# Will this change to a Trainium2 kernel pass its check?

The kernel runs 3 model parts in a row (gemma, jetmoe, whisper) on the 8 cores of one Trainium2 chip. It is written with Tile and Bass and kept as a source tree under src/, which a build step joins into one file. The check builds it, runs it in the instruction-level simulator with the race detector on, and compares the outputs with a reference. The source before the change passes.

## The change

~~~diff
--- a/src/common/stream.py
+++ b/src/common/stream.py
@@ -1,5 +1,6 @@
 from src.common.arena import width
 SEMAPHORES = 12
+PACKET = 13000
 class Stream:
     def __init__(self, tc, arena, span):
         self.tc, self.nc, self.arena = tc, tc.nc, arena
@@ -29,9 +30,21 @@
         t = self._next(name, shape, dtype)
         sem = self.sems[self.turn % len(self.sems)]
         self.turn += 1
-        with self.tc.tile_critical(name="stream", done={(sem, 16 * len(sources)): [t]}):
+        done = {}
+        with self.tc.tile_critical(name="stream", done=done):
+            n = 0
             for s in sources:
-                out, in_ = s if isinstance(s, tuple) else (lambda t: t[: shape[0]], s)
-                self.nc.sync.dma_start(out=out(t), in_=in_).then_inc(sem, 16)
+                out, in_ = (s[0](t), s[1]) if isinstance(s, tuple) else (t[: shape[0]], s)
+                for a, b in self._pieces(in_, dtype):
+                    self.nc.sync.dma_start(out=out[:, a:b], in_=in_[:, a:b]).then_inc(sem, 16)
+                    n += 1
+            done[(sem, 16 * n)] = [t]
         return t
+    @staticmethod
+    def _pieces(source, dtype):
+        rows = source.shape[1]
+        if len(source.shape) < 3:
+            return [(0, rows)]
+        step = max(1, PACKET // (8 * source.shape[2] * width(dtype)))
+        return [(a, min(a + step, rows)) for a in range(0, rows, step)]
 
--- a/src/gemma/attention.py
+++ b/src/gemma/attention.py
@@ -9,23 +9,26 @@
     nc.vector.memset(m[:, 128:256], 0.0)
     nc.vector.tensor_scalar(m[:, 256:384], c.ramp[:, 0:128], c.row[:, 0:1], HIDE, ALU.is_gt, ALU.mult)
     return m
-def weights(k, qT, kT, m, i):
-    nc = k.nc
-    first = max(0, i - 2)
-    n = (i - first + 1) * 128
-    ps = k.acc([128, 384])
-    k.matmuls(ps[:, 0:n], ((qT[:, e, i * 128 : (i + 1) * 128], kT[:, e, first * 128 : (i + 1) * 128]) for e in range(2)))
-    th = k.place("g_th", [128, 384], F32, at=1536 * (i % 2))
-    nc.scalar.activation(th[:, 0:n], ps[:, 0:n], ACT.Tanh, scale=0.0625 / CAP)
-    st = k.place("g_soft", [128, 4], F32, at=32 * i)
-    nc.vector.tensor_tensor(th[:, 0:n], th[:, 0:n], m[:, 384 - n : 384], ALU.add)
-    nc.vector.reduce_max(st[:, 0:1], th[:, 0:n], axis=k.X)
-    nc.vector.tensor_scalar(st[:, 1:2], st[:, 0:1], -CAP, None, ALU.mult)
-    p = k.place("g_p", [128, 384], BF16, at=768 * i)
-    nc.scalar.activation(p[:, 0:n], th[:, 0:n], ACT.Exp, scale=CAP, bias=st[:, 1:2], accum_out=st[:, 2:3])
-    nc.vector.reciprocal(st[:, 3:4], st[:, 2:3])
-    nc.vector.tensor_scalar(p[:, 0:n], p[:, 0:n], st[:, 3:4], None, ALU.mult)
-    return p
+def weights(k, qT, kT, m, blocks):
+    nc, todo = k.nc, []
+    for i in blocks:
+        first = max(0, i - 2)
+        n = (i - first + 1) * 128
+        ps = k.acc([128, 384])
+        k.matmuls(ps[:, 0:n], ((qT[:, e, i * 128 : (i + 1) * 128], kT[:, e, first * 128 : (i + 1) * 128]) for e in range(2)))
+        th = k.place("g_th", [128, 384], F32, at=1536 * (i % 2))
+        nc.scalar.activation(th[:, 0:n], ps[:, 0:n], ACT.Tanh, scale=0.0625 / CAP)
+        p = k.place("g_p", [128, 384], BF16, at=768 * i)
+        todo.append((th[:, 0:n], m[:, 384 - n : 384], p[:, 0:n], k.place("g_soft", [128, 4], F32, at=32 * i)))
+    for th, mask_, p, st in todo:
+        nc.vector.tensor_tensor(th, th, mask_, ALU.add)
+        nc.vector.reduce_max(st[:, 0:1], th, axis=k.X)
+        nc.vector.tensor_scalar(st[:, 1:2], st[:, 0:1], -CAP, None, ALU.mult)
+        nc.scalar.activation(p, th, ACT.Exp, scale=CAP, bias=st[:, 1:2], accum_out=st[:, 2:3])
+    for th, mask_, p, st in todo:
+        nc.vector.reciprocal(st[:, 3:4], st[:, 2:3])
+        nc.vector.tensor_scalar(p, p, st[:, 3:4], None, ALU.mult)
+    return {i: one[2] for i, one in zip(blocks, todo)}
 def mix(k, p, v, rs, i, mixT):
     first = max(0, i - 2)
     nb = i - first + 1
--- a/src/gemma/front.py
+++ b/src/gemma/front.py
@@ -13,12 +13,13 @@
         self.x.append(self.k.stream.load("x", [128, D], BF16, self.k.ins["gemma_x"][i * 128 : (i + 1) * 128, :]))
     def room(self):
         self.xT = [self.k.stream.room("xT", [128, KT, 256], BF16) for _ in range(2)]
-    def stats(self):
+    def squares(self, i):
         k = self.k
         junk = k.place("g_junk", [128, D], BF16)
-        for i in range(TT):
-            k.nc.scalar.activation(junk[:], self.x[i][:], ACT.Square, accum_out=self.sums[:, i : i + 1])
-        rstd(k.nc, self.rs, self.sums[:, 0:TT], D, EPS)
+        k.nc.scalar.activation(junk[:], self.x[i][:], ACT.Square, accum_out=self.sums[:, i : i + 1])
+    def scales(self, g):
+        at = slice(2 * g, 2 * g + 2)
+        rstd(self.k.nc, self.rs[:, at], self.sums[:, at], D, EPS)
     def transpose(self, i, cols):
         k, at = self.k, slice(i % 2 * 128, i % 2 * 128 + 128)
         for g in range(0, KT, 6):
--- a/src/gemma/layer.py
+++ b/src/gemma/layer.py
@@ -2,7 +2,7 @@
 from src.common.order import Event
 from src.gemma import attention, ffn, front, qkv, stages
 from src.gemma.config import BLOCKS, D, FT, KT, TT
-SCATTERED, GATHERED = 9000, 9000
+SCATTERED, GATHERED = 8000, 6000
 class Gemma:
     def __init__(self, k):
         self.k = k
@@ -33,15 +33,11 @@
     def prepare(self):
         self.cols = front.columns(self.k, self.gains)
         self.mask = attention.mask(self.k)
-        self.front.stats()
     def load_ffn(self):
         self.blocks, self.down = ffn.load_hidden(self.k), ffn.load_down(self.k)
-    def attend(self, round1):
+    def attend(self, round1, meanwhile):
         k, f = self.k, self.front
         p = {}
-        def tile(i):
-            yield from f.transpose(i, self.cols)
-            yield from qkv.values(k, self.wv, f.xT[i // 2], i, self.v)
         def group(g):
             for w, out in ((self.wk, self.kT), (self.wq, self.qT)):
                 yield from qkv.rotated(k, w, f.xT[g], self.tabs, g, out)
@@ -51,21 +47,29 @@
             yield from ffn.to_rows(k, self.mixT, lambda f, n: self.wo[:, f, n : n + ffn.CHUNK], i, self.send[i], range(D))
             landed = round1.scatter(self.recv[i][:], self.send[i][:])
             k.line.spawn(self.middle(i, landed, round1), rank=1, delay=SCATTERED)
-        yield from qkv.fill(k, self.tabs, f.rs)
-        yield from tile(0)
-        yield from tile(1)
+        for i in (0, 1):
+            f.squares(i)
+            yield from f.transpose(i, self.cols)
+        f.scales(0)
+        for i in (0, 1):
+            yield from qkv.values(k, self.wv, f.xT[0], i, self.v)
+        yield from qkv.fill(k, self.tabs, f.rs, 0)
         yield from group(0)
-        for i in (0, 1):
-            p[i] = attention.weights(k, self.qT, self.kT, self.mask, i)
-            yield 300
-        yield from tile(2)
-        yield from tile(3)
+        for i in (2, 3):
+            f.squares(i)
+            yield from f.transpose(i, self.cols)
+        p.update(attention.weights(k, self.qT, self.kT, self.mask, (0, 1)))
+        yield 600
+        for i in (2, 3):
+            yield from qkv.values(k, self.wv, f.xT[1], i, self.v)
+        f.scales(1)
         yield from rows_out(0)
         yield from rows_out(1)
+        yield from qkv.fill(k, self.tabs, f.rs, 1)
         yield from group(1)
-        for i in (2, 3):
-            p[i] = attention.weights(k, self.qT, self.kT, self.mask, i)
-            yield 500, 3000 * (i == 3)
+        p.update(attention.weights(k, self.qT, self.kT, self.mask, (2, 3)))
+        yield 1200
+        yield from meanwhile
         yield from rows_out(2)
         yield from rows_out(3)
     def middle(self, i, landed, round1):
--- a/src/gemma/qkv.py
+++ b/src/gemma/qkv.py
@@ -10,16 +10,18 @@
         nc.scalar.dma_start(out=raw[:], in_=k.ins[f"gemma_{name}"].rearrange("(i p) e -> p i e", p=128))
         out.append((raw, k.place(f"{name}T", [128, TOK], F32)))
     return out
-def fill(k, tabs, rs):
+def fill(k, tabs, rs, g):
     nc = k.nc
-    for n, (raw, t) in enumerate(tabs):
-        ps = k.acc([128, TOK])
-        for i in range(TT):
-            scaled = k.place("g_cs", [128, 128], F32, at=512 * (i % 2))
+    ps = k.acc([128, 2, 256])
+    for n, (raw, _) in enumerate(tabs):
+        for j in range(2):
+            scaled = k.place("g_cs", [128, 128], F32, at=512 * (j % 2))
+            i = 2 * g + j
             nc.vector.tensor_scalar(scaled[:], raw[:, i, :], rs[:, i : i + 1], None, ALU.mult)
-            nc.tensor.transpose(ps[:, i * 128 : (i + 1) * 128], scaled[:], k.consts.ident32[:])
-        nc.scalar.copy(t[:], ps[:])
-        yield mm(4 * TT, 128)
+            nc.tensor.transpose(ps[:, n, j * 128 : j * 128 + 128], scaled[:], k.consts.ident32[:])
+    for n, (_, t) in enumerate(tabs):
+        nc.scalar.copy(t[:, g * 256 : g * 256 + 256], ps[:, n, :])
+    yield mm(16, 128)
 def rotated(k, w, xT, tabs, g, out):
     nc = k.nc
     at = slice(g * 256, g * 256 + 256)
--- a/src/jetmoe/layer.py
+++ b/src/jetmoe/layer.py
@@ -4,7 +4,7 @@
 from src.common.order import Event
 from src.jetmoe import combine, dispatch, experts, gates, shared
 from src.jetmoe.config import BLOCKS, CAP, CUTS, D, EPS, FT, KT, PARTS, SHARED_TILES, TT, WIDTH
-SCATTERED, GATHERED = 9000, 9000
+SCATTERED, GATHERED = 8000, 6000
 class JetMoe:
     def __init__(self, k, gemma):
         self.k, self.gemma = k, gemma
--- a/src/schedule.py
+++ b/src/schedule.py
@@ -26,8 +26,8 @@
         k.line = Timeline()
         gemma, whisper = Gemma(k), Whisper(k)
         gemma.load_vectors()
+        gemma.load()
         whisper.memory.load()
-        gemma.load()
         gemma.rows.load()
         slots = Slots(k)
         whisper.load_vectors()
@@ -38,10 +38,9 @@
         every = k.stream.room("every", [128, 8, 4, WIDTH], BF16, fill=True)
         rounds = k.exchange
         def main():
-            yield from whisper.memory.turn()
             gemma.prepare()
+            yield from gemma.attend(rounds.open([*gemma.recv[0:4], gemma.hT], 8), whisper.memory.turn())
             yield from whisper.remember(gemma.cols[:, 54:57])
-            yield from gemma.attend(rounds.open([*gemma.recv[0:4], gemma.hT], 8))
             slots.make(k)
             moe.slots = slots
             whisper.prepare()
~~~

## Review

The diff packs several transposes and two tables into shared tiles and reorders loads in src/schedule.py, stream slots and g_ scratch tiles. Start from the names in the diff: where are g_junk, g_cs, g_th, g_soft, g_p, xT and the stream declared, and who else uses stream.load in src/?

~~~text
$ grep -rnE 'g_junk|g_cs|g_th|g_soft|g_p\b|def place|def acc|stream\.(load|room)|Stream\(|xT\b.*room|memory\.(turn|load)' src
src/jetmoe/experts.py:11:            gate_up.append(k.stream.load(f"m_{name}", [128, KT, w], BF16, src))
src/jetmoe/experts.py:15:        down.append(k.stream.load("m_down", [128, FT, w], BF16, src))
src/jetmoe/shared.py:8:    return k.stream.load("s_gu", [128, KT, 2, SHARED], BF16, *w)
src/jetmoe/shared.py:10:    return [k.stream.load("s_sd", [n, D], BF16, k.ins["jetmoe_w_sd"][at : at + n, :]) for at, n in SHARED_TILES]
src/whisper/selfattn.py:7:    w = {n: k.stream.load(f"w_{n}", [128, KT, MINE], BF16, k.ins[f"whisper_w_{n}"].rearrange("(k p) f -> p k f", p=128)) for n in "qkv"}
src/whisper/selfattn.py:9:    o = k.stream.load(
src/whisper/cross.py:7:    q = k.stream.load("w_cq", [128, KT, MINE], BF16, k.ins["whisper_w_cq"].rearrange("(k p) f -> p k f", p=128))
src/whisper/cross.py:9:    o = k.stream.load(
src/whisper/ffn.py:5:    up = k.stream.load("w_up", [128, KT, HIDDEN], BF16, k.ins["whisper_w_up"].rearrange("(k p) f -> p k f", p=128))
src/whisper/ffn.py:6:    down = k.stream.load("w_down", [128, FT, D], BF16, k.ins["whisper_w_down"].rearrange("(f p) d -> p f d", p=128))
src/schedule.py:29:        whisper.memory.load()
src/schedule.py:38:        every = k.stream.room("every", [128, 8, 4, WIDTH], BF16, fill=True)
src/schedule.py:41:            yield from whisper.memory.turn()
src/gemma/front.py:13:        self.x.append(self.k.stream.load("x", [128, D], BF16, self.k.ins["gemma_x"][i * 128 : (i + 1) * 128, :]))
src/gemma/front.py:15:        self.xT = [self.k.stream.room("xT", [128, KT, 256], BF16) for _ in range(2)]
src/gemma/front.py:18:        junk = k.place("g_junk", [128, D], BF16)
src/gemma/attention.py:18:    th = k.place("g_th", [128, 384], F32, at=1536 * (i % 2))
src/gemma/attention.py:20:    st = k.place("g_soft", [128, 4], F32, at=32 * i)
src/gemma/attention.py:24:    p = k.place("g_p", [128, 384], BF16, at=768 * i)
src/gemma/ffn.py:19:            pair.append(k.stream.load(f"g_{name}", [128, KT, 384], BF16, src))
src/gemma/ffn.py:24:    blocks = [k.stream.load("g_down", [128, FT, CHUNK], BF16, src[:, :, n : n + CHUNK]) for n in range(0, D, CHUNK)]
src/gemma/qkv.py:18:            scaled = k.place("g_cs", [128, 128], F32, at=512 * (i % 2))
src/common/arena.py:18:    def place(self, name, shape, dtype, at=0):
src/common/kernel.py:17:        self.stream = Stream(tc, self.arena, "ring")
src/common/kernel.py:22:    def place(self, name, shape, dtype, at=0):
src/common/kernel.py:24:    def acc(self, shape, dtype=F32, ring=(0, 1, 2, 3)):
src/plan.py:13:    ("g_rot", 4096), ("g_th", 3072), ("g_p", 3072), ("g_pT", 1536), ("g_cs", 1024), ("g_soft", 128),
src/plan.py:41:    s["g_junk"] = (s["recv"][0], 4608)
src/build.py:181:    def place(name):
~~~

The grep gave the g_ sizes at src/plan.py:13 and put g_junk at recv[0] in src/plan.py:41; other places are taken through src/common/arena.py:18. g_junk is now written between transposes, later than before. What does the plan place in the span that starts at recv[0], and where do the cosT and sinT tables and the ring lie?

~~~text
$ cat -n src/plan.py | sed -n '1,75p'
1	from src.common.arena import KB, SBUF_BYTES
2	CONSTS = (
3	    ("c_ramp", 1024), ("c_row", 32), ("c_ident", 256), ("c_ident32", 512), ("c_fold", 480), ("c_fold0", 480), ("c_fold1", 480),
4	    ("c_same", 512), ("vec_cols", 256), ("w_rows", 256), ("w_cols", 384), ("w_bv", 640), ("w_bias", 2304),
5	)
6	ROWS = (
7	    ("g_own", 3072), ("g_x1", 6144), ("g_y0", 3072), ("g_gain", 1536), ("g_row", 256), ("g_h", 1536), ("g_shard", 1152), ("row_junk", 768), ("row_sum", 1536),
8	    ("g_stat", 32),
9	)
10	SLOTS = (("m_small", 512), ("m_pick", 1280), ("m_back0", 1024), ("m_back1", 1024), ("m_hsT0", 1024), ("m_hsT1", 1024))
11	ATTENTION = (
12	    ("g_qT", 2048), ("g_kT", 2048), ("g_v", 2048), ("g_mixT", 2048), ("cosT", 2048), ("sinT", 2048), ("cos_in", 1024), ("sin_in", 1024),
13	    ("g_rot", 4096), ("g_th", 3072), ("g_p", 3072), ("g_pT", 1536), ("g_cs", 1024), ("g_soft", 128),
14	)
15	FFN = (("g_hid", 9216), ("g_gelu", 4096), ("gap", 8320), ("m_tri", 512), ("m_scaled", 1280), ("m_hs", 704), ("m_silu", 1408))
16	EXPERT = (("m_hgT", 5120), ("m_hidT", 7040), ("m_y", 8192), ("m_act", 1280))
17	WHISPER = (
18	    ("w_x", 1536), ("w_hT", 1920), ("w_qT", 576), ("w_kT", 576), ("w_v", 640), ("w_sc", 1920), ("w_p", 3072), ("w_pT", 2304), ("w_mix", 640),
19	    ("w_mixT", 576), ("w_part", 2560), ("w_hid", 960), ("w_small", 512), ("w_st", 64), ("w_tail", 192), ("w_mask", 384),
20	)
21	TRAFFIC = (("w_h", 3 * 3072), ("w_recv", 3 * 2560), ("w_every", 512))
22	def stack(spans, base, items):
23	    for name, size in items:
24	        spans[name] = (base, size)
25	        base += (size + 31) // 32 * 32
26	    return base
27	def sbuf_map():
28	    s = {}
29	    at = 0
30	    for items in (CONSTS, ROWS, SLOTS, (("w_ckT", 4608), ("w_cv", 3840), ("send", 9216), ("recv", 18432))):
31	        at = stack(s, at, items)
32	    regions = (
33	        ((("g_hT", 18432),), (("m_h_all", 18432),), TRAFFIC),
34	        (ATTENTION, FFN, EXPERT, WHISPER, (("c_tmp", 1024), ("c_tmp2", 32))),
35	    )
36	    for region in regions:
37	        at = max(stack(s, at, items) for items in region)
38	    s["c_mask"] = (s["m_hsT0"][0], 1536)
39	    s["vec_rows"] = (s["send"][0], 256)
40	    s["m_hT"], s["m_yT"] = (s["m_y"][0], 8192), (s["m_hgT"][0], 5120)
41	    s["g_junk"] = (s["recv"][0], 4608)
42	    s["ring"] = (at, (SBUF_BYTES - at) // 64 * 64)
43	    return s
~~~

The map lays g_junk over the first 4608 of recv's 18432 bytes (src/plan.py:30 and 41), while cosT, sinT, g_th, g_p and g_cs have spans in ATTENTION. Other cores scatter into recv, and squares(2) now runs after rounds.open names recv. How does src/gemma/layer.py make recv, x and the tables, and in what order?

~~~text
$ cat -n src/gemma/layer.py | sed -n '1,80p'
1	from src.common.arena import BF16
2	from src.common.order import Event
3	from src.gemma import attention, ffn, front, qkv, stages
4	from src.gemma.config import BLOCKS, D, FT, KT, TT
5	SCATTERED, GATHERED = 9000, 9000
6	class Gemma:
7	    def __init__(self, k):
8	        self.k = k
9	        self.front, self.rows = front.Front(k), stages.Rows(k)
10	        self.qT, self.kT = (k.place(n, [128, 2, 512], BF16) for n in ("g_qT", "g_kT"))
11	        self.v = k.place("g_v", [128, TT, 256], BF16)
12	        self.mixT = k.place("g_mixT", [128, 2, 512], BF16)
13	        self.hid = k.place("g_hid", [128, FT, 512], BF16)
14	        self.send = [k.place("send", [128, D], BF16, at=4608 * (i % 2)) for i in range(8)]
15	        self.recv = [k.place("recv", [128, D], BF16, at=4608 * (i % 4)) for i in range(8)]
16	        self.hT = k.place("g_hT", [128, TT, 8, 288], BF16)
17	        self.ready = [Event() for _ in range(TT)]
18	        self.done = [Event() for _ in range(TT)]
19	    def load(self):
20	        k, s = self.k, self.k.stream
21	        w = lambda n: s.load(f"g_{n}", [128, KT, 256], BF16, k.ins[f"gemma_w_{n}"].rearrange("(k p) f -> p k f", p=128))
22	        self.front.load(0)
23	        self.wv = w("v")
24	        self.front.load(1)
25	        self.wk, self.wq = w("k"), w("q")
26	        self.front.load(2)
27	        self.front.load(3)
28	        self.front.room()
29	        self.wo = s.load("g_o", [128, 2, D], BF16, k.ins["gemma_w_o"].rearrange("(k p) d -> p k d", p=128))
30	    def load_vectors(self):
31	        self.gains = front.gains(self.k)
32	        self.tabs = qkv.tables(self.k)
33	    def prepare(self):
34	        self.cols = front.columns(self.k, self.gains)
35	        self.mask = attention.mask(self.k)
36	        self.front.stats()
37	    def load_ffn(self):
38	        self.blocks, self.down = ffn.load_hidden(self.k), ffn.load_down(self.k)
39	    def attend(self, round1):
40	        k, f = self.k, self.front
41	        p = {}
42	        def tile(i):
43	            yield from f.transpose(i, self.cols)
44	            yield from qkv.values(k, self.wv, f.xT[i // 2], i, self.v)
45	        def group(g):
46	            for w, out in ((self.wk, self.kT), (self.wq, self.qT)):
47	                yield from qkv.rotated(k, w, f.xT[g], self.tabs, g, out)
48	        def rows_out(i):
49	            attention.mix(k, p[i], self.v, f.rs, i, self.mixT)
50	            yield 1000
51	            yield from ffn.to_rows(k, self.mixT, lambda f, n: self.wo[:, f, n : n + ffn.CHUNK], i, self.send[i], range(D))
52	            landed = round1.scatter(self.recv[i][:], self.send[i][:])
53	            k.line.spawn(self.middle(i, landed, round1), rank=1, delay=SCATTERED)
54	        yield from qkv.fill(k, self.tabs, f.rs)
55	        yield from tile(0)
56	        yield from tile(1)
57	        yield from group(0)
58	        for i in (0, 1):
59	            p[i] = attention.weights(k, self.qT, self.kT, self.mask, i)
60	            yield 300
61	        yield from tile(2)
62	        yield from tile(3)
63	        yield from rows_out(0)
64	        yield from rows_out(1)
65	        yield from group(1)
66	        for i in (2, 3):
67	            p[i] = attention.weights(k, self.qT, self.kT, self.mask, i)
68	            yield 500, 3000 * (i == 3)
69	        yield from rows_out(2)
70	        yield from rows_out(3)
71	    def middle(self, i, landed, round1):
72	        k = self.k
73	        landed()
74	        arrivals = []
75	        send = lambda shard: arrivals.append(round1.gather(self.hT[:, i], shard))
76	        yield from self.rows.middle(i, self.recv[i], self.cols[:, 18:36], send)
77	        yield 300, GATHERED
78	        arrivals[0]()
79	        k.line.fire(self.ready[i], 0)
80	    def inner(self):
~~~

The map puts g_junk on recv[0], and layer.py in the diff passes round1.scatter a recv tile. Which file defines the exchange's open and scatter, and which lines of src/ open a round?

~~~text
$ grep -rnE 'def (open|scatter|gather|ready|arm|close)|\.open\(|\.scatter\(|class (Exchange|Round)|exchange =' src
src/jetmoe/layer.py:65:        exchange = round3()
src/jetmoe/layer.py:68:            landed = exchange.scatter(self.recv[i][:], self.send[i][:])
src/whisper/layer.py:29:    def gathered(self, exchange, n, x, st, gain, bias):
src/whisper/layer.py:38:    def scattered(self, exchange, n, part, columns, x, bias, new):
src/whisper/layer.py:40:        landed = exchange.scatter(self.recv[n][:, 0:columns], part[:])
src/whisper/layer.py:59:        exchange = k.exchange.current
src/schedule.py:44:            yield from gemma.attend(rounds.open([*gemma.recv[0:4], gemma.hT], 8))
src/schedule.py:49:            second = rounds.open([*gemma.recv[4:8], moe.h_all], 8)
src/schedule.py:52:            third = lambda: rounds.open([*moe.recv, whisper.h_all[0], every], 6)
src/schedule.py:58:            rounds.open([*whisper.buffers, every], SENDS + 1)
src/gemma/layer.py:52:            landed = round1.scatter(self.recv[i][:], self.send[i][:])
src/gemma/layer.py:92:            landed = round2.scatter(recv[:], send[:])
src/common/exchange.py:8:class Round:
src/common/exchange.py:15:    def scatter(self, recv, send):
src/common/exchange.py:17:    def gather(self, every, mine):
src/common/exchange.py:19:    def gather_rows(self, every, mine, blocks):
src/common/exchange.py:33:class Exchange:
src/common/exchange.py:36:    def open(self, outs, sends):
src/common/exchange.py:41:    def close(self):
src/common/kernel.py:18:        self.exchange = Exchange(tc)
~~~

rounds.open gets recv[0:4] at src/schedule.py:44, before attend starts, and layer.py 36 ran stats in prepare, ahead of that; the definition lies in src/common/exchange.py:33-41. What does open do to recv, and what does scatter wait for?

~~~text
$ cat -n src/common/exchange.py | sed -n '1,60p'
1	from concourse import mybir
2	from concourse.replica_groups import get_cc_xor_peer_info
3	Pool = mybir.EngineType.Pool
4	ALL = [list(range(8))]
5	SCATTER = "R (S a) d -> S (R a) d"
6	GATHER = "R p f -> S p R f"
7	GATHER_ROWS = "R (b a) n -> S (R a) (b n)"
8	class Round:
9	    def __init__(self, tc, cc):
10	        self.tc, self.cc, self.free = tc, cc, list(cc.sems)
11	    def _send(self, out, in_, **pattern):
12	        sem = self.free.pop(0)
13	        n = self.cc.remote_dma_broadcast_einops(out, in_, remote_sem=sem, **pattern)
14	        return lambda: self.cc.wait_inc(sem, n, acquire=[out])
15	    def scatter(self, recv, send):
16	        return self._send(recv, send, rearrange=SCATTER, sizes={"S": 8})
17	    def gather(self, every, mine):
18	        return self._send(every, mine, repeat=GATHER)
19	    def gather_rows(self, every, mine, blocks):
20	        return self._send(every, mine, repeat=GATHER_ROWS, sizes={"b": blocks})
21	    def to_first(self, every, mine):
22	        sem = self.free.pop(0)
23	        for arm in self.tc.SwitchCoreId([Pool]):
24	            rank = arm.logical % 8
25	            peers = {r: get_cc_xor_peer_info(arm.logical, rank ^ r, node_id_4=arm.node_id_4) for r in range(8) if r != rank}
26	            if rank:
27	                to = peers[0]
28	                self.cc.remote_dma(
29	                    every[:, rank], mine, remote_sem=sem, pid=to.peer_pid, routing_id=to.peer_routing_id, dma_engine_mask=to.peer_dma_mask)
30	            else:
31	                self.cc.wait_entry_barrier(synchronizes=[every])
32	                self.cc.wait_inc(sem, sum(p.peer_dma_mask.bit_count() for p in peers.values()), acquire=[every])
33	class Exchange:
34	    def __init__(self, tc):
35	        self.tc, self.context = tc, None
36	    def open(self, outs, sends):
37	        self.close()
38	        self.context = self.tc.collective(replica_groups=ALL, shared_outs=[t[:, :] if len(t.shape) == 2 else t[:] for t in outs], sems=sends)
39	        self.current = Round(self.tc, self.context.__enter__())
40	        return self.current
41	    def close(self):
42	        if self.context:
43	            assert not self.current.free, f"{len(self.current.free)} sends of the round are missing"
44	            self.context.__exit__(None, None, None)
45	            self.context = None
~~~

Exchange.open passes recv as a shared output to tc.collective (exchange.py 38), and the function that Round._send returns calls wait_inc with acquire=[out] (14). squares takes g_junk from k.place (src/common/kernel.py:22); the arena's own place is at src/common/arena.py:18. How does the arena place g_junk over recv[0]?

~~~text
$ cat -n src/common/arena.py | sed -n '1,60p'
1	import concourse.bass as bass
2	from concourse import mybir
3	F32 = mybir.dt.float32
4	BF16 = mybir.dt.bfloat16
5	I32 = mybir.dt.int32
6	KB = 1024
7	SBUF_BYTES = 206 * KB
8	BANK = 2 * KB
9	def width(dtype):
10	    return 2 if dtype == BF16 else 4
11	class Arena:
12	    def __init__(self, tc, stack, spans):
13	        self.tc, self.spans = tc, spans
14	        self.pool = stack.enter_context(tc.tile_pool(name="arena", bufs=1))
15	        self.banks = stack.enter_context(tc.tile_pool(name="banks", bufs=1, space=bass.MemoryType.PSUM))
16	        self.turn = {}
17	        self.count = 0
18	    def place(self, name, shape, dtype, at=0):
19	        offset, size = self.spans[name]
20	        need = width(dtype)
21	        for n in shape[1:]:
22	            need *= n
23	        assert at + need <= size, f"{name}: {at} + {need} > {size}"
24	        assert offset + size <= SBUF_BYTES, f"{name} ends at {offset + size}"
25	        return self.raw(name, shape, dtype, offset + at)
26	    def raw(self, name, shape, dtype, offset):
27	        self.count += 1
28	        full = [128, *shape[1:]]
29	        t = self.pool.tile(full, dtype, name=f"{name}_{self.count}", offset=offset)
30	        return t
31	    def bank(self, ring, shape, dtype=F32):
32	        i = self.turn.get(ring, 0)
33	        self.turn[ring] = i + 1
34	        self.count += 1
35	        return self.banks.tile([128, *shape[1:]], dtype, name=f"ps{self.count}", offset=ring[i % len(ring)] * BANK)
~~~

Which file in lib/concourse defines collective, wait_entry_barrier and shared_outs?

~~~text
$ grep -rnE 'shared_outs|def collective|wait_entry_barrier|entry_barrier' lib/concourse
(library or docs, not printed)
~~~

Placing in arena.py 25-29 gives each call a fresh pool tile at a fixed offset, so g_junk and recv[0] overlap as two tiles. Which docs lines say what overlapping fixed-offset tiles wait for, when a tile is released, and what collective entry holds?

~~~text
$ grep -rnE 'offset=|overlap|shared_outs|entry barrier|last (use|access)|released? (when|at|after|on)|implicit release' docs
(library or docs, not printed)
~~~

The grep pointed to docs/trainium-docs/programming-models/02-tile.md lines 48-87, which says overlapping offset tiles get added waits at a tile's first write, and names other cores' writes. Does that page say what happens to an older tile when a newer one on its bytes is written?

~~~text
$ cat -n docs/trainium-docs/programming-models/02-tile.md | sed -n '40,100p'
(library or docs, not printed)
~~~

The page 02-tile.md says that the first write of a tile placed with offset= waits for the last use of tiles written earlier on its bytes. Hazard A: g_junk and recv[0] wait on each other if entry writes recv[0]; hazard B: peers overwrite g_junk. Where does tile.py emit the entry signal?

~~~text
$ grep -rnE 'def (collective|__enter__|__exit__|wait_entry|_entry|_release|_alloc)|shared_outs|barrier_signal|barrier_notify|release=|synchronizes' lib/concourse/tile.py
(library or docs, not printed)
~~~

The list points to collective in lib/concourse/tile.py at line 2266, with a second function taking shared_outs near 2329, and to _entry_here at 1931. Hazards A and B turn on the entry. Does entering emit a signal that names recv[0] as released, as written, or neither?

~~~text
$ cat -n lib/concourse/tile.py | sed -n '2325,2404p'
(library or docs, not printed)
~~~

The docstring says that the call starts the barrier and that, except on HBM pairs, the high-priority first step carries the shared APs; these lines did not show whether that counts as a write of recv[0]. Does the code after line 2404 hand shared_outs to the first signal as an operand that Tile would treat as a user or writer?

~~~text
$ cat -n lib/concourse/tile.py | sed -n '2404,2483p'
(library or docs, not printed)
~~~

These lines gather shared_outs into shared_aps (2429) and begin the first signal (2482-2483), but stop inside its operand list, so they did not show whether recv[0] is written there. 02-tile.md 48 and 87 make that likely. Remaining question: does the build find g_junk and recv[0] waiting on each other? Open: stream pieces and their done counts, PSUM use in qkv.fill, load order.

## Verdict

1. The change moves the four Square activations from prepare into attend. They write g_junk, which src/plan.py:41 lays on the 4608 bytes of recv[0] (layer.py 15).
2. Before, prepare ran stats (layer.py 36) ahead of rounds.open, whose arguments include recv[0] (schedule.py 44), so g_junk was finished before recv[0] was announced. Now rounds.open is evaluated first, as an argument of attend, and squares(0) to squares(3) follow.
3. exchange.py 38 passes recv as shared_outs; tile.py's docstring (2353-2355) says that, except on HBM pairs, the first barrier step carries the shared APs. The signal is therefore likely the first write of recv[0].
4. By 02-tile.md 48, g_junk's first write must then wait for the last use of recv[0]. Those uses are the scatter (layer.py 52) and middle, which reads recv[0] after landed (73, 76). The scatter follows mix, which takes f.rs (49), and rs comes from the sums that squares writes along with g_junk. The waits form a circle, likely reported by the build.
5. If the signal did not hold recv[0], peers could write over g_junk: a data race. The signal's operands were not read, so this stays open but weighs less.
6. Still open, weighed lower: the stream's done counts and pieces, the PSUM tile in qkv.fill, the changed load order and delays.

Forecast: deadlock.

## The check

~~~text
tile_stack_gemma_jetmoe_whisper.py: 33 modules, 1423 lines
E   concourse.bass_interp.DeadlockException: Deadlock detected!
E   Tile w_cv_77_273 (needed by I-6229, InstRemoteWaitInc from src/common/stream.py:34) is waiting for a slot of tag 'offset=114400 bytes=6400 bufs=1 align_bytes=32' of pool 'arena' (bufs=1); live tiles on the bytes of that tag's free slots: g_v_66_199, x_65_194.
E   Tile g_gate_84_342 (needed by I-6234, InstRemoteWaitInc from src/common/stream.py:34) is waiting for a slot of tag 'offset=136160 bytes=13824 bufs=1 align_bytes=32' of pool 'arena' (bufs=1); live tiles on the bytes of that tag's free slots: g_k_68_214, g_q_69_224.
E   Tile g_gate_88_394 (needed by I-6254, InstRemoteWaitInc from src/common/stream.py:34) is waiting for a slot of tag 'offset=191456 bytes=13824 bufs=1 align_bytes=32' of pool 'arena' (bufs=1); live tiles on the bytes of that tag's free slots: mem_75_254, w_ck_76_264.
E   Tile g_up_85_355 (needed by I-6239, InstRemoteWaitInc from src/common/stream.py:34) is waiting for a slot of tag 'offset=149984 bytes=13824 bufs=1 align_bytes=32' of pool 'arena' (bufs=1); live tiles on the bytes of that tag's free slots: g_q_69_224, xT_72_244, x_70_234, x_71_239.
E   Tile g_gate_86_368 (needed by I-6244, InstRemoteWaitInc from src/common/stream.py:34) is waiting for a slot of tag 'offset=163808 bytes=13824 bufs=1 align_bytes=32' of pool 'arena' (bufs=1); live tiles on the bytes of that tag's free slots: xT_72_244, xT_73_246.
E   Tile g_up_87_381 (needed by I-6249, InstRemoteWaitInc from src/common/stream.py:34) is waiting for a slot of tag 'offset=177632 bytes=13824 bufs=1 align_bytes=32' of pool 'arena' (bufs=1); live tiles on the bytes of that tag's free slots: g_o_74_248, mem_75_254, xT_73_246.
E   Tile memT_78_282 (needed by I-283, InstMemset from src/common/stream.py:17) is waiting for a slot of tag 'offset=120800 bytes=15360 bufs=1 align_bytes=32' of pool 'arena' (bufs=1); live tiles on the bytes of that tag's free slots: g_k_68_214, g_v_66_199, x_67_209.
E   Tile g_junk_145_862 (needed by I-863, InstActivation from src/gemma/front.py:19) is waiting for a slot of tag 'offset=50272 bytes=4608 bufs=1 align_bytes=32' of pool 'arena' (bufs=1); all of that tag's slots are held by recv_41_162.
E   If the tiles on a line above must be live at the same time, raise bufs= for their tag or give some of them another tag.
E   If tiles on the same bytes must be live at the same time, give one of them other bytes, for example with offset= or a larger ring window.
Core 0 deadlocked waiting for tile slot w_cv_77_273 (space=SB, bytes=819200, tag=Some("offset=114400 bytes=6400 bufs=1 align_bytes=32_arena_95")) in I-6229
Core 0 deadlocked waiting for tile slot g_gate_84_342 (space=SB, bytes=1769472, tag=Some("offset=136160 bytes=13824 bufs=1 align_bytes=32_arena_95")) in I-6234
Core 0 deadlocked waiting for tile slot g_gate_88_394 (space=SB, bytes=1769472, tag=Some("offset=191456 bytes=13824 bufs=1 align_bytes=32_arena_95")) in I-6254
Core 0 deadlocked waiting for tile slot g_up_85_355 (space=SB, bytes=1769472, tag=Some("offset=149984 bytes=13824 bufs=1 align_bytes=32_arena_95")) in I-6239
Core 0 deadlocked waiting for tile slot g_gate_86_368 (space=SB, bytes=1769472, tag=Some("offset=163808 bytes=13824 bufs=1 align_bytes=32_arena_95")) in I-6244
Core 0 deadlocked waiting for tile slot g_up_87_381 (space=SB, bytes=1769472, tag=Some("offset=177632 bytes=13824 bufs=1 align_bytes=32_arena_95")) in I-6249
Core 0 deadlocked waiting for tile slot memT_78_282 (space=SB, bytes=1966080, tag=Some("offset=120800 bytes=15360 bufs=1 align_bytes=32_arena_95")) in I-283
Core 0 deadlocked waiting for tile slot g_junk_145_862 (space=SB, bytes=589824, tag=Some("offset=50272 bytes=4608 bufs=1 align_bytes=32_arena_95")) in I-863
(cores stuck: [0]; every core's waits and its program are in check.log)
1 failed
~~~

## Finding the cause

The build reports g_junk_145_862 at offset 50272 waiting for recv_41_162, which answers one side of the question: g_junk waits for the slot that recv_41_162 holds. g_junk needs bytes free from attend's start to squares(3). Which lines place tiles on send, recv or vec_rows before g_junk's last use, and would send's second half be free?

~~~text
$ grep -rnE '"send"|"recv"|vec_rows|g_junk|\.send\b|self\.send|w_ckT|w_cv"|c_tmp' src
src/jetmoe/layer.py:12:        self.send = [k.place("send", [128, D], BF16, at=4608 * (i % 2)) for i in range(TT)]
src/jetmoe/layer.py:13:        self.recv = [k.place("recv", [128, D], BF16, at=4608 * i) for i in range(TT)]
src/jetmoe/layer.py:67:            yield from combine.tile(k, i, self.slots, y, self.hsT, self.sd, self.send[i])
src/jetmoe/layer.py:68:            landed = exchange.scatter(self.recv[i][:], self.send[i][:])
src/whisper/memory.py:8:        self.kT = k.place("w_ckT", [128, 3, FRAMES], BF16)
src/whisper/memory.py:9:        self.v = k.place("w_cv", [128, RT, MINE], BF16)
src/gemma/layer.py:14:        self.send = [k.place("send", [128, D], BF16, at=4608 * (i % 2)) for i in range(8)]
src/gemma/layer.py:15:        self.recv = [k.place("recv", [128, D], BF16, at=4608 * (i % 4)) for i in range(8)]
src/gemma/layer.py:47:            yield from ffn.to_rows(k, self.mixT, lambda f, n: self.wo[:, f, n : n + ffn.CHUNK], i, self.send[i], range(D))
src/gemma/layer.py:48:            landed = round1.scatter(self.recv[i][:], self.send[i][:])
src/gemma/layer.py:94:            send, recv = self.send[4 + i], self.recv[4 + i]
src/gemma/front.py:18:        junk = k.place("g_junk", [128, D], BF16)
src/gemma/front.py:34:    rows = k.place("vec_rows", [128, 128], BF16)
src/common/consts.py:7:        ramp_i = place("c_tmp", [128, 256], I32)
src/common/consts.py:11:        row_i = place("c_tmp2", [128, 4], I32)
src/plan.py:30:    for items in (CONSTS, ROWS, SLOTS, (("w_ckT", 4608), ("w_cv", 3840), ("send", 9216), ("recv", 18432))):
src/plan.py:34:        (ATTENTION, FFN, EXPERT, WHISPER, (("c_tmp", 1024), ("c_tmp2", 32))),
src/plan.py:39:    s["vec_rows"] = (s["send"][0], 256)
src/plan.py:41:    s["g_junk"] = (s["recv"][0], 4608)
~~~

send's second half is written in src/gemma/layer.py at rows_out(1), after squares(3), and vec_rows takes 256 bytes of its first half, so that half-span looks free. The report also has memT_78_282 waiting for g_k and g_v. Does src/whisper/memory.py, now loaded after gemma, show a cycle of its own?

~~~text
$ cat -n src/whisper/memory.py | sed -n '1,60p'
1	from src.common.arena import BF16
2	from src.common.kernel import ALU
3	from src.common.order import mm
4	from src.whisper.config import D, FRAMES, KT, MINE, RT, TILES
5	class Memory:
6	    def __init__(self, k):
7	        self.k = k
8	        self.kT = k.place("w_ckT", [128, 3, FRAMES], BF16)
9	        self.v = k.place("w_cv", [128, RT, MINE], BF16)
10	        self.bias = k.place("w_bv", [128, MINE], BF16)
11	    def load(self):
12	        k, s = self.k, self.k.stream
13	        self.mem = s.load("mem", [128, RT, D], BF16, k.ins["whisper_mem"].rearrange("(f p) d -> p f d", p=128))
14	        self.w = [s.load(f"w_{n}", [128, KT, MINE], BF16, k.ins[f"whisper_w_{n}"].rearrange("(k p) f -> p k f", p=128)) for n in ("ck", "cv")]
15	        self.memT = s.room("memT", [128, KT, FRAMES], BF16)
16	        k.nc.scalar.dma_start(out=self.bias[:], in_=k.ins["whisper_b_cv"][0:MINE].partition_broadcast(128))
17	    def turn(self):
18	        k = self.k
19	        for kt in range(KT):
20	            ps = k.tr([128, RT, 128])
21	            for j in range(RT):
22	                k.nc.tensor.transpose(ps[:, j, :], self.mem[:, j, kt * 128 : kt * 128 + 128], k.consts.ident[:])
23	            k.evac(self.memT[:, kt, :], ps[:].rearrange("p j t -> p (j t)"))
24	            yield mm(RT, 128)
25	    def keys(self, bias):
26	        k = self.k
27	        for m, (at, n) in enumerate(TILES):
28	            for c in range(0, FRAMES, 384):
29	                ps = k.acc([128, 384])
30	                k.matmuls(ps[0:n, :], ((self.w[0][:, kt, at : at + n], self.memT[:, kt, c : c + 384]) for kt in range(KT)))
31	                k.nc.vector.tensor_scalar(self.kT[0:n, m, c : c + 384], ps[0:n, :], bias[0:n, m : m + 1], None, ALU.add)
32	                yield mm(KT, 384)
33	    def values(self):
34	        k = self.k
35	        for f in range(RT):
36	            ps = k.acc([128, MINE])
37	            k.matmuls(ps[:], ((self.memT[:, kt, f * 128 : f * 128 + 128], self.w[1][:, kt, :]) for kt in range(KT)))
38	            k.nc.vector.tensor_tensor(self.v[:, f, :], ps[:], self.bias[:], ALU.add)
39	            yield mm(KT, MINE)
~~~

The report names memT's memset at src/common/stream.py:17 and InstRemoteWaitInc instructions at line 34. How does the stream place ring tiles, and which engine does the memset and the DMAs?

~~~text
$ cat -n src/common/stream.py | sed -n '1,52p'
1	from src.common.arena import width
2	SEMAPHORES = 12
3	PACKET = 13000
4	class Stream:
5	    def __init__(self, tc, arena, span):
6	        self.tc, self.nc, self.arena = tc, tc.nc, arena
7	        self.base, self.size = arena.spans[span]
8	        self.cursor, self.turn = 0, 0
9	        self.sems = [tc.alloc_semaphore(f"stream{n}") for n in range(SEMAPHORES)]
10	    def restart(self):
11	        self.cursor = 0
12	    def room(self, name, shape, dtype, fill=False):
13	        t = self._next(name, shape, dtype)
14	        if fill:
15	            self.nc.vector.memset(t[:], 0.0)
16	        else:
17	            self.nc.vector.memset(t[0:1, 0, 0:1], 0.0)
18	        return t
19	    def _next(self, name, shape, dtype):
20	        need = width(dtype)
21	        for n in shape[1:]:
22	            need *= n
23	        need = (need + 63) // 64 * 64
24	        if self.cursor + need > self.size:
25	            self.cursor = 0
26	        t = self.arena.raw(name, shape, dtype, self.base + self.cursor)
27	        self.cursor += need
28	        return t
29	    def load(self, name, shape, dtype, *sources):
30	        t = self._next(name, shape, dtype)
31	        sem = self.sems[self.turn % len(self.sems)]
32	        self.turn += 1
33	        done = {}
34	        with self.tc.tile_critical(name="stream", done=done):
35	            n = 0
36	            for s in sources:
37	                out, in_ = (s[0](t), s[1]) if isinstance(s, tuple) else (t[: shape[0]], s)
38	                for a, b in self._pieces(in_, dtype):
39	                    self.nc.sync.dma_start(out=out[:, a:b], in_=in_[:, a:b]).then_inc(sem, 16)
40	                    n += 1
41	            done[(sem, 16 * n)] = [t]
42	        return t
43	    @staticmethod
44	    def _pieces(source, dtype):
45	        rows = source.shape[1]
46	        if len(source.shape) < 3:
47	            return [(0, rows)]
48	        step = max(1, PACKET // (8 * source.shape[2] * width(dtype)))
49	        return [(a, min(a + step, rows)) for a in range(0, rows, step)]
~~~

The report lists g_v, g_k and x tiles as live on bytes wanted by memT, and all of these belong to attend. Where in src/schedule.py are the loads issued and in what order do main, meanwhile and remember follow each other?

~~~text
$ cat -n src/schedule.py | sed -n '20,75p'
20	            rows = out[i * 128 : (i + 1) * 128, b * WIDTH : b * WIDTH + w].rearrange("(r a) n -> a r n", a=16)
21	            k.nc.sync.dma_start(out=rows, in_=every[b * 16 : b * 16 + 16, :, i, 0:w])
22	    yield 0
23	def run(tc, ins, outs):
24	    with ExitStack() as stack:
25	        k = Kernel(tc, stack, sbuf_map(), ins, outs)
26	        k.line = Timeline()
27	        gemma, whisper = Gemma(k), Whisper(k)
28	        gemma.load_vectors()
29	        gemma.load()
30	        whisper.memory.load()
31	        gemma.rows.load()
32	        slots = Slots(k)
33	        whisper.load_vectors()
34	        gemma.load_ffn()
35	        moe = JetMoe(k, gemma)
36	        moe.load()
37	        whisper.load()
38	        every = k.stream.room("every", [128, 8, 4, WIDTH], BF16, fill=True)
39	        rounds = k.exchange
40	        def main():
41	            gemma.prepare()
42	            yield from gemma.attend(rounds.open([*gemma.recv[0:4], gemma.hT], 8), whisper.memory.turn())
43	            yield from whisper.remember(gemma.cols[:, 54:57])
44	            slots.make(k)
45	            moe.slots = slots
46	            whisper.prepare()
47	            yield from gemma.inner()
48	            second = rounds.open([*gemma.recv[4:8], moe.h_all], 8)
49	            k.line.spawn(moe.share(), rank=8)
50	            yield from gemma.outer(second, moe.take_over(second))
51	            third = lambda: rounds.open([*moe.recv, whisper.h_all[0], every], 6)
52	            yield from moe.main(third, lambda: k.line.spawn(collected(k, rounds.current, gemma.rows.y0, every, outs[0]), rank=4))
53	            yield moe.finished[0]
54	            yield from whisper.main(rounds.current, last_round, moe.y1[0:64, 0, :])
55	        def last_round():
56	            yield moe.finished[3]
57	            rounds.open([*whisper.buffers, every], SENDS + 1)
58	            yield from collected(k, rounds.current, moe.y1, every, outs[1])
59	        k.line.spawn(main(), rank=5)
60	        with tc.manual_schedule(engines={E.PE, E.Pool, E.Activation, E.DVE}):
61	            k.line.run()
62	            rounds.close()
63	        print(f"PE timeline: {k.line.now / 1e3:.0f} us, waiting {k.line.stalls / 1e3:.0f} us")
~~~

The ring wraps memT (memory.py 15) onto bytes of x_67, g_k and g_v, which attend uses. The blocked pair is g_junk and recv[0]. Does placing g_junk over send's second half, written first at rows_out(1), let the kernel pass?

The message names g_junk_145_862 (InstActivation, src/gemma/front.py:19) waiting for the slot held by recv_41_162. src/plan.py:41 lays g_junk on the bytes of recv[0]. The change deletes stats from prepare and calls squares inside attend, while rounds.open([*gemma.recv[0:4], gemma.hT], 8) at src/schedule.py:42 is evaluated as attend's argument, before squares(0). The barrier signal likely already holds recv[0], so that g_junk waits for its last use. The other tiles on the list (w_cv, memT, g_gate, g_up) wait for tiles that attend uses, such as x, g_k and g_v, and for mem and w_ck of src/whisper/memory.py, likely as followers.

~~~diff
--- a/src/plan.py
+++ b/src/plan.py
@@ -38,7 +38,7 @@
     s["c_mask"] = (s["m_hsT0"][0], 1536)
     s["vec_rows"] = (s["send"][0], 256)
     s["m_hT"], s["m_yT"] = (s["m_y"][0], 8192), (s["m_hgT"][0], 5120)
-    s["g_junk"] = (s["recv"][0], 4608)
+    s["g_junk"] = (s["send"][0] + 4608, 4608)
     s["ring"] = (at, (SBUF_BYTES - at) // 64 * 64)
     return s
 
~~~

The build should find no cycle, because send[1] is first written in rows_out(1), after the four squares, and no peer writes it. The kernel likely passes; the stream pieces and their counts remain unproved until the run.

~~~text
tile_stack_gemma_jetmoe_whisper.py: 33 modules, 1423 lines
Relative error of output 0 in the simulator: 6.394e-03
Relative error of output 1 in the simulator: 7.468e-03
Relative error of output 2 in the simulator: 9.029e-03
1 passed
~~~

## Why

src/plan.py:41 laid g_junk on the 4608 bytes of recv[0]. The change moved the Square activations that write g_junk from prepare into attend, behind rounds.open, which takes recv[0] as a shared output. Tile's scheduler stopped the build: g_junk_145_862 waited for a slot held by recv_41_162. The scatter into recv[0] comes after mix, which takes f.rs, and f.rs comes from the sums of those same activations. Moving g_junk to send's second half, with nothing else altered, made the check pass, so the shared bytes were decisive; that the barrier signal is what held recv[0] is likely, but the runs do not isolate it.

Here g_junk on recv[0] held with its Square activations ahead of rounds.open and failed with them behind it, while on send's second half it held with them behind it.

Read before the verdict: src/plan.py:1-75, src/gemma/layer.py:1-80, src/common/exchange.py:1-60, src/common/arena.py:1-60, docs/trainium-docs/programming-models/02-tile.md:40-100, lib/concourse/tile.py:2325-2404, lib/concourse/tile.py:2404-2483.
